# Will this change to a Trainium2 kernel pass its check?

The kernel runs 3 model parts in a row (stable3, qwenmoe, mobilellm) on the 8 cores of one Trainium2 chip. It is written with Tile and Bass and kept as a source tree under src/, which a build step joins into one file. The check builds it, runs it in the instruction-level simulator with the race detector on, and compares the outputs with a reference. The source before the change passes.

## The change

~~~diff
--- a/src/common/consts.py
+++ b/src/common/consts.py
@@ -1,7 +1,7 @@
 import ml_dtypes
 import numpy as np
 from src.common.norms import EPS
-from src.common.types import CORES
+from src.common.types import BF16, CORES, F32
 OWN = 12
 def tables():
     p = np.arange(128)
@@ -11,6 +11,14 @@
 def picks():
     t, i, core = np.arange(8 * OWN)[None, :, None], np.arange(OWN)[None, None, :], np.arange(CORES)[:, None, None]
     return t == OWN * (core // 2) + i
+def buffers(a, extra):
+    a.add("consts", (128, sum(t.shape[1] for t in (tables() | extra).values())), BF16, "start", "end")
+    a.add("picks", (8 * OWN, OWN), BF16, "start", "end")
+    a.add("ones", (128, 128), BF16, "start", "end")
+    a.add("ones32", (128, 128), F32, "start", "q_gate_up")
+    a.add("one", (128, 1), F32, "start", "end")
+    a.add("eps", (128, 1), F32, "start", "end")
+    a.bank("warm_ps", (128, 512), F32, 3)
 class Consts:
     def __init__(self, k, extra):
         self.k, self.at = k, {}
--- a/src/common/exchange.py
+++ b/src/common/exchange.py
@@ -1,6 +1,6 @@
 from src.common.types import EVERY_CORE
 class Exchange:
-    def __init__(self, k, out, stream=None):
+    def __init__(self, k, out, stream):
         self.k, self.out = k, out
         self.block = k.tc.collective(replica_groups=EVERY_CORE, shared_outs=[out], sems=1, stream=stream)
         self.cc = self.block.__enter__()
--- a/src/common/gains.py
+++ b/src/common/gains.py
@@ -1,4 +1,4 @@
-from src.common.types import BF16
+from src.common.types import BF16, F32
 VECTORS = [("stable3_g_m", 20, 5), ("stable3_b_m", 20, 5), ("qwenmoe_g_m", 16, 16), ("mobilellm_g_a", 9, 3), ("mobilellm_g_m", 9, 3)]
 COLUMNS = sum(n for _, n, _ in VECTORS)
 def load(k):
@@ -21,6 +21,8 @@
         at += n
     raise KeyError(name)
 def buffers(a):
+    a.add("gains", (128, COLUMNS), F32, "s_norm", "end")
+    a.bank("gains_ps", (128, COLUMNS), F32, 5)
     for name, n, step in VECTORS:
         a.add(f"raw_{name}", (n // step, 128 * step), BF16, "start", "s_norm")
 
--- a/src/mobilellm/finish.py
+++ b/src/mobilellm/finish.py
@@ -5,7 +5,7 @@
     parts = k.buf("m_parts")
     exchange.send(k.buf("m_part")[:], lambda r: parts[:, r, :, :])
 def run(k):
-    keep_warm(k, 5)
+    keep_warm(k, 2)
     with Section(k, "m_finish") as s:
         nc, own, parts, yT, y = k.nc, k.buf("m_part"), k.buf("m_parts"), k.buf("m_yT"), k.buf("m_y")
         ps = k.bank("m_y_ps")
--- a/src/mobilellm/mlp.py
+++ b/src/mobilellm/mlp.py
@@ -6,12 +6,12 @@
 from src.common.types import ACT
 from src.common.views import steps
 from src.mobilellm.config import BATCH, FC, HALVES, K, SEQS, STEP, WIDTH
-def run(k):
+def run(k, meanwhile):
     with Section(k, "m_mlp", banks=(2, 3, 4, 5, 6, 7)) as s:
         x = [k.bank(f"m_x3_ps{i}") for i, (lo, hi) in enumerate(HALVES)]
         summed = add_pairs(k, s, x)
         h_done, sq_done = norm(k, s, x, summed)
-        down(k, s, products(k, s, h_done, sq_done))
+        down(k, s, products(k, s, h_done, sq_done, meanwhile))
 def add_pairs(k, s, x):
     zs, done = k.buf("m_zs"), []
     for ps, (lo, hi) in zip(x, HALVES):
@@ -33,7 +33,7 @@
     for ps, (lo, hi) in zip(x, HALVES):
         s.mark("act", nc.scalar.copy(x3[:, lo:hi, :], ps[:]))
     return h_done, sq_done
-def products(k, s, h_done, sq_done):
+def products(k, s, h_done, sq_done, meanwhile):
     nc, h, t, r, sq = k.nc, k.buf("m_h"), k.buf("m_t"), k.buf("m_r3"), k.buf("m_sq3")
     ss, ready = k.bank("m_ss3_ps"), {}
     ps = {name: k.bank(f"m_{name}_ps") for name, bank in (("gate", 7), ("up", 4))}
@@ -47,6 +47,7 @@
                 total = s.mark("pe", accumulate(k, ss[:], [(k.const.ones[:], sq[:, j, :]) for j in range(K)]))
         ready[name] = s.mark("pe", mm)
         s.free(w, ready[name])
+    meanwhile(s)
     s.wait("dve", total)
     s.wait("dve", inverse_root_by_steps(k, s, r[:, 0, :], ss[:], WIDTH, r[:, 1, :], r[:, 2, :]))
     factor = r[:, 0, :].unsqueeze(1).to_broadcast([128, FC, BATCH])
--- a/src/mobilellm/plan.py
+++ b/src/mobilellm/plan.py
@@ -79,6 +79,6 @@
     views = (lambda t: t[0:E, 0:GROUP, :], lambda t: t[E : 2 * E, 0:GROUP, :], lambda t: t[0:E, GROUP:, :])
     return [Load("m_wo", (128, CHUNKS, WIDTH), BF16, [(view, w[h]) for h, view in enumerate(views)])]
 SHAPES = {"gate": (128, K, HIDDEN), "up": (128, K, HIDDEN), "down": (128, FC, WIDTH)}
-def mlp(k, names):
-    return [Load(f"m_w{n}", SHAPES[n], BF16, [(by_step, rows(k, f"w_{n}"))]) for n in names]
+def mlp(k):
+    return [Load(f"m_w{n}", SHAPES[n], BF16, [(by_step, rows(k, f"w_{n}"))]) for n in SHAPES]
 
--- a/src/schedule.py
+++ b/src/schedule.py
@@ -18,29 +18,20 @@
 import src.stable3.norm as s_norm
 import src.stable3.plan as s_plan
 from src.common.arena import Arena
-from src.common.consts import Consts
 from src.common.exchange import Spread
-from src.common import gains, norms
+from src.common import consts, gains, norms
 from src.common.kernel import Kernel
 from src.common.stream import Stream
 from src.common.to_first import Gather
-from src.common.types import BF16, ENGINE, F32
+from src.common.types import ENGINE
 STAGES = ["start", "s_norm", "s_gate_up", "s_down", "s_hand", "q_norm", "q_gate_up", "q_down", "q_hand", "m_attn", "m_out", "m_mlp", "m_finish", "end"]
 RING = 136 * 1024
 LIMIT = 207 * 1024
 ORDERED = {ENGINE.PE, ENGINE.Activation, ENGINE.DVE, ENGINE.Pool, ENGINE.SP}
 def plan():
     a = Arena(STAGES, RING, LIMIT)
-    a.add("consts", (128, 128 + 12 + 128 + 512 + 12 + 256), BF16, "start", "end")
-    a.add("picks", (96, 12), BF16, "start", "end")
-    a.add("ones32", (128, 128), F32, "start", "q_gate_up")
-    a.add("one", (128, 1), F32, "start", "end")
-    a.add("eps", (128, 1), F32, "start", "end")
+    consts.buffers(a, m_tables.tables())
     gains.buffers(a)
-    a.bank("gains_ps", (128, gains.COLUMNS), F32, 5)
-    a.bank("warm_ps", (128, 512), F32, 3)
-    a.add("gains", (128, gains.COLUMNS), F32, "s_norm", "end")
-    a.add("ones", (128, 128), BF16, "start", "end")
     s_plan.buffers(a)
     q_plan.buffers(a)
     m_plan.buffers(a)
@@ -50,69 +41,67 @@
     k = Kernel(tc, ins, outs, plan())
     with tc.tile_pool(name="sbuf", bufs=1) as k.sbuf, tc.psum_pool(name="psum", bufs=1) as k.psum, tc.manual_schedule(engines=ORDERED):
         k.stream = Stream(k, 0, RING)
-        load = k.stream.load
-        s_norm.load(k)
-        k.pid = k.nc.gpsimd.partition_id()
-        gains.load(k)
-        k.const = Consts(k, m_tables.tables())
-        load(s_plan.gate_up(k))
-        q_enter.load(k)
-        s_hand.load(k)
-        m_enter.load(k)
-        parts = Spread(k, k.buf("s_recv")[0:96, :])
-        norms.use_roots(k)
-        s_norm.run(k)
-        gains.run(k)
-        s_norm.transpose(k)
-        q_enter.gates(k)
-        s_gate_up.run(k)
-        norms.use_roots(k)
-        load(s_plan.down(k))
-        s_down.run(k)
-        s_hand.scatter(k, parts)
-        rows = Spread(k, k.buf("q_y0")[:], stream="second")
-        load(m_plan.cache(k, "k"))
-        load(q_plan.gate_up(k, 0) + q_plan.gate_up(k, 1))
-        s_hand.spread(k, rows)
-        m_cache.run(k)
-        parts = Spread(k, k.buf("q_recv")[:])
-        m_enter.rotation(k)
-        q_norm.run(k)
-        q_gate_up.run(k, 0)
-        q_gate_up.run(k, 1)
-        for x in (2, 3):
-            load(q_plan.gate_up(k, x))
-            q_gate_up.run(k, x)
-        load(q_plan.down(k, "down", 0, 1152))
-        norms.use_roots(k)
-        q_down.first(k)
-        load(m_plan.qk(k))
-        q_hand.send(k, parts)
-        halves = Spread(k, k.buf("m_zs")[:], stream="second")
-        m_enter.clear(k)
-        load(m_plan.cache(k, "v"))
-        load(m_plan.v(k))
-        load(m_plan.out(k))
-        q_down.Rest(k, 0).run()
-        q_down.Rest(k, 1).run()
-        third = q_down.Rest(k, 2)
-        m_attention.run(k, q_hand.hand_over(k, m_config.STEP), third.products)
-        load(m_plan.mlp(k, ("gate", "up")))
-        load(q_plan.down(k, "late", 1152, 2048))
-        load(m_plan.mlp(k, ("down",)))
-        s_hand.store(k, k.buf("q_y0"))
-        m_attention.send(k, halves)
-        rest = Spread(k, k.buf("q_recv2")[:], stream="rows")
-        third.copy_out()
-        q_down.Rest(k, 3).run()
-        q_down.Rest(k, 4).run()
-        q_hand.scatter_rows(k, rest)
-        last = Gather(k, k.buf("m_parts")[:])
-        m_mlp.run(k)
-        m_finish.send(k, last)
-        rest = Gather(k, k.buf("q_y1")[:], stream="rows")
-        q_hand.rows(k)
-        q_hand.send_rows(k, rest)
-        m_finish.run(k)
-        q_hand.store(k)
+        begin(k)
+        stable3(k)
+        parts = qwenmoe(k)
+        mobilellm(k, parts)
+def begin(k):
+    s_norm.load(k)
+    k.pid = k.nc.gpsimd.partition_id()
+    gains.load(k)
+    k.const = consts.Consts(k, m_tables.tables())
+    k.stream.load(s_plan.gate_up(k))
+    q_enter.load(k)
+    s_hand.load(k)
+    m_enter.load(k)
+def stable3(k):
+    sums = Spread(k, k.buf("s_recv")[0:96, :], "sums")
+    norms.use_roots(k)
+    s_norm.run(k)
+    gains.run(k)
+    s_norm.transpose(k)
+    q_enter.gates(k)
+    s_gate_up.run(k)
+    norms.use_roots(k)
+    k.stream.load(s_plan.down(k))
+    s_down.run(k)
+    s_hand.scatter(k, sums)
+    rows = Spread(k, k.buf("q_y0")[:], "rows")
+    k.stream.load(m_plan.cache(k, "k") + q_plan.gate_up(k, 0) + q_plan.gate_up(k, 1))
+    s_hand.spread(k, rows)
+    m_cache.run(k)
+    m_enter.rotation(k)
+def qwenmoe(k):
+    sums = Spread(k, k.buf("q_recv")[:], "sums")
+    q_norm.run(k)
+    for x in range(4):
+        k.stream.load(q_plan.gate_up(k, x) if x > 1 else [])
+        q_gate_up.run(k, x)
+    k.stream.load(q_plan.down(k, "down", 0, 1152))
+    norms.use_roots(k)
+    q_down.first(k)
+    k.stream.load(m_plan.qk(k))
+    q_hand.send(k, sums)
+    return [q_down.Rest(k, n) for n in range(5)]
+def mobilellm(k, rest):
+    halves = Spread(k, k.buf("m_zs")[:], "rows")
+    m_enter.clear(k)
+    k.stream.load(m_plan.cache(k, "v") + m_plan.v(k) + m_plan.out(k))
+    rest[0].run()
+    rest[1].run()
+    m_attention.run(k, q_hand.hand_over(k, m_config.STEP), rest[2].products)
+    k.stream.load(q_plan.down(k, "late", 1152, 2048) + m_plan.mlp(k))
+    s_hand.store(k, k.buf("q_y0"))
+    m_attention.send(k, halves)
+    parts = Gather(k, k.buf("m_parts")[:], "sums")
+    rest[2].copy_out()
+    rest[3].run()
+    m_mlp.run(k, rest[4].products)
+    m_finish.send(k, parts)
+    rest[4].copy_out()
+    q_hand.scatter_rows(k, Spread(k, k.buf("q_recv2")[:], "output"))
+    q_hand.rows(k)
+    q_hand.send_rows(k, Gather(k, k.buf("q_y1")[:], "output"))
+    m_finish.run(k)
+    q_hand.store(k)
 
~~~

## Review

The change regroups src/schedule.py into the functions begin, stable3, qwenmoe and mobilellm, renames collective streams to sums, rows and output, and moves the last Rest products into m_mlp. This look asks how q_down.Rest in src/qwenmoe/down.py uses banks and sections, since its products now run inside the m_mlp section.

~~~text
$ cat -n src/qwenmoe/down.py | sed -n '1,42p'
1	from src.common.section import Section
2	from src.qwenmoe.config import BANK, CHUNKS, PARTS, PASS_ON, SPANS
3	LAST = len(CHUNKS) - 1
4	def rows(c):
5	    return PARTS[CHUNKS[c][1]][1]
6	def weights(k, name, c):
7	    return k.stream["q_{}{}_{}".format(name, *CHUNKS[c])]
8	def first(k):
9	    with Section(k, "q_first") as s:
10	        twice, part = k.buf("q_twice"), k.buf("q_part")
11	        banks = [k.bank(f"q_first_ps{n}") for n in range(PASS_ON // BANK)]
12	        ready = []
13	        for c in range(LAST + 1):
14	            w = weights(k, "down", c)
15	            for n, ps in enumerate(banks):
16	                mm = k.nc.tensor.matmul(ps[:], twice[0 : rows(c), c, :], w[:, n * BANK : (n + 1) * BANK], start=c == 0, stop=c == LAST)
17	                ready += [s.mark("pe", mm)] if c == LAST else []
18	        for n, ps in enumerate(banks):
19	            lane = ("dve", "act")[n % 2]
20	            s.wait(lane, ready[n])
21	            s.mark(lane, k.evac(part[:, n * BANK : (n + 1) * BANK], ps[:], lane))
22	class Rest:
23	    def __init__(self, k, n):
24	        self.k, self.n = k, n
25	        self.name, self.at, self.to, self.width = SPANS[n]
26	        self.lane, self.tile = ("dve", "act")[n % 2], None
27	    def products(self, s):
28	        k, hidT = self.k, self.k.buf("q_hidT")
29	        self.tile = k.bank(f"q_rest_ps{self.n}")
30	        for c in range(LAST + 1):
31	            w = weights(k, self.name, c)[:, self.at : self.at + self.width]
32	            mm = k.nc.tensor.matmul(self.tile[:], hidT[0 : rows(c), c, :], w, start=c == 0, stop=c == LAST)
33	        return s.mark("pe", mm)
34	    def out(self, s, *marks):
35	        s.wait(self.lane, *marks)
36	        s.mark(self.lane, self.k.evac(self.k.buf("q_rest")[:, self.to : self.to + self.width], self.k.touch(self.tile)[:], self.lane))
37	    def run(self):
38	        with Section(self.k, f"q_rest{self.n}") as s:
39	            self.out(s, self.products(s))
40	    def copy_out(self):
41	        with Section(self.k, f"q_rest{self.n}_out") as s:
42	            self.out(s)
~~~

Rest.products takes bank q_rest_ps{n}. This look asks which banks m_mlp uses around the new meanwhile call.

~~~text
$ cat -n src/mobilellm/mlp.py | sed -n '1,69p'
1	from src.common import rows
2	from src.common.gains import columns
3	from src.common.matmul import accumulate
4	from src.common.norms import inverse_root_by_steps
5	from src.common.section import Section
6	from src.common.types import ACT
7	from src.common.views import steps
8	from src.mobilellm.config import BATCH, FC, HALVES, K, SEQS, STEP, WIDTH
9	def run(k):
10	    with Section(k, "m_mlp", banks=(2, 3, 4, 5, 6, 7)) as s:
11	        x = [k.bank(f"m_x3_ps{i}") for i, (lo, hi) in enumerate(HALVES)]
12	        summed = add_pairs(k, s, x)
13	        h_done, sq_done = norm(k, s, x, summed)
14	        down(k, s, products(k, s, h_done, sq_done))
15	def add_pairs(k, s, x):
16	    zs, done = k.buf("m_zs"), []
17	    for ps, (lo, hi) in zip(x, HALVES):
18	        out = steps(ps[:, 0, 0:1], (SEQS, 4), (BATCH, hi - lo), (1, SEQS))
19	        halves = [steps(zs[:, half, lo, 0:1], (2 * K * SEQS, 4), (SEQS, hi - lo), (1, SEQS)) for half in (0, 1)]
20	        done.append(s.mark("pe", accumulate(k, out, [(k.const.ident, half) for half in halves])))
21	    return done
22	def norm(k, s, x, summed):
23	    nc, h, sq, x3, g = k.nc, k.buf("m_h"), k.buf("m_sq3"), k.buf("m_x3"), columns(k, "mobilellm_g_m")
24	    h_done, sq_done = [None, None], [None, None]
25	    for turn in range(2):
26	        mine, other = turn, 1 - turn
27	        (lo, hi), (lo2, hi2) = HALVES[mine], HALVES[other]
28	        s.wait("dve", summed[mine], *[m for m in (sq_done[mine],) if m])
29	        s.wait("act", summed[other], *[m for m in (h_done[other],) if m])
30	        h_done[mine] = s.mark("dve", nc.vector.tensor_mul(h[:, lo:hi, :], x[mine][:], g[:, lo:hi].unsqueeze(2).to_broadcast([128, hi - lo, BATCH])))
31	        sq_done[other] = s.mark("act", nc.scalar.activation(sq[:, lo2:hi2, :], x[other][:], ACT.Square))
32	    s.wait("act", *h_done)
33	    for ps, (lo, hi) in zip(x, HALVES):
34	        s.mark("act", nc.scalar.copy(x3[:, lo:hi, :], ps[:]))
35	    return h_done, sq_done
36	def products(k, s, h_done, sq_done):
37	    nc, h, t, r, sq = k.nc, k.buf("m_h"), k.buf("m_t"), k.buf("m_r3"), k.buf("m_sq3")
38	    ss, ready = k.bank("m_ss3_ps"), {}
39	    ps = {name: k.bank(f"m_{name}_ps") for name, bank in (("gate", 7), ("up", 4))}
40	    s.wait("pe", *h_done)
41	    for name in ("gate", "up"):
42	        w = k.stream[f"m_w{name}"]
43	        for c in range(FC):
44	            mm = accumulate(k, ps[name][:, c, :], [(w[:, j, rows.columns(c, STEP)], h[:, j, :]) for j in range(K)])
45	            if (name, c) == ("gate", 0):
46	                s.wait("pe", *sq_done)
47	                total = s.mark("pe", accumulate(k, ss[:], [(k.const.ones[:], sq[:, j, :]) for j in range(K)]))
48	        ready[name] = s.mark("pe", mm)
49	        s.free(w, ready[name])
50	    s.wait("dve", total)
51	    s.wait("dve", inverse_root_by_steps(k, s, r[:, 0, :], ss[:], WIDTH, r[:, 1, :], r[:, 2, :]))
52	    factor = r[:, 0, :].unsqueeze(1).to_broadcast([128, FC, BATCH])
53	    for i, name in enumerate(("gate", "up")):
54	        s.wait("dve", ready[name])
55	        scaled = s.mark("dve", nc.vector.tensor_mul(t[:, i, :, :], ps[name][:], factor))
56	        if name == "gate":
57	            s.wait("act", scaled)
58	            silu = s.mark("act", nc.scalar.activation(t[:, 2, :, :], t[:, 0, :, :], ACT.Silu))
59	    s.wait("dve", scaled, silu)
60	    return s.mark("dve", nc.vector.tensor_mul(k.buf("m_hidT")[:], t[:, 1, :, :], t[:, 2, :, :]))
61	def down(k, s, hid_done):
62	    hidT, w, part = k.buf("m_hidT"), k.stream["m_wdown"], k.buf("m_part")
63	    s.wait("pe", hid_done)
64	    for i, ((lo, hi), lane) in enumerate(zip(HALVES, ("act", "dve"))):
65	        ps = k.bank(f"m_down_ps{i}")
66	        for j in range(lo, hi):
67	            mm = accumulate(k, ps[:, j - lo, :], [(w[:, c, rows.columns(j, STEP)], hidT[:, c, :]) for c in range(FC)])
68	        s.wait(lane, s.mark("pe", mm))
69	        s.mark(lane, k.evac(part[:, lo:hi, :], ps[:], lane))
~~~

The products of Rest write a bank named q_rest_ps{n} and read q_hidT and streamed weights. This look asks where src/qwenmoe/plan.py places those banks and buffers, and until which stage they live.

~~~text
$ cat -n src/qwenmoe/plan.py | sed -n '1,49p'
1	from src.common import turn
2	from src.common.stream import Load
3	from src.common.types import BF16, F32
4	from src.qwenmoe.config import BANK, BLOCK, BLOCKS, CHUNKS, EXPERTS, K, LOADS, OWN, PARTS, PASS_ON, SPANS, STEP, TOKENS, WIDTH
5	def buffers(a):
6	    a.add("q_gates16", (TOKENS, EXPERTS), BF16, "start", "s_gate_up")
7	    a.add("q_gates", (128, EXPERTS, TOKENS), F32, "s_norm", "q_gate_up")
8	    a.add("q_y0", (TOKENS, 2560), BF16, "s_hand", "end")
9	    a.add("q_sq", (TOKENS, WIDTH), BF16, "q_norm", "q_gate_up")
10	    a.add("q_stat", (TOKENS, 4), F32, "q_norm", "q_gate_up")
11	    a.add("q_diagonal", (TOKENS, TOKENS), F32, "q_norm", "q_gate_up")
12	    a.add("q_r", (128, BLOCKS, TOKENS), F32, "q_norm", "q_gate_up")
13	    turn.buffers(a, "q_xT", K, TOKENS, "q_norm", "q_gate_up")
14	    for i in range(2):
15	        a.add(f"q_gate{i}", (128, len(PARTS), TOKENS), F32, "q_gate_up", "q_gate_up")
16	        a.add(f"q_sg{i}", (128, len(PARTS), TOKENS), F32, "q_gate_up", "q_gate_up")
17	        a.add(f"q_up{i}", (128, len(PARTS), TOKENS), F32, "q_gate_up", "q_gate_up")
18	    a.add("q_hidT", (128, len(CHUNKS), TOKENS), BF16, "q_gate_up", "m_out")
19	    a.add("q_twice", (128, len(CHUNKS), TOKENS), BF16, "q_gate_up", "q_down")
20	    a.add("q_part", (TOKENS, PASS_ON), BF16, "q_down", "q_hand")
21	    a.add("q_recv", (TOKENS, PASS_ON), BF16, "start", "q_hand")
22	    a.add("q_rest", (TOKENS, WIDTH), BF16, "q_hand", "m_finish")
23	    a.add("q_recv2", (TOKENS, WIDTH), BF16, "m_out", "m_finish")
24	    a.add("q_own", (OWN, WIDTH), BF16, "m_out", "end")
25	    a.add("q_y1", (TOKENS, WIDTH), BF16, "q_hand", "end")
26	    a.bank("q_r_ps", (128, TOKENS), F32, 4)
27	    a.bank("q_gates_ps", (128, EXPERTS, TOKENS), F32, 5)
28	    for i, name in enumerate(("gate", "up")):
29	        a.bank(f"q_{name}_ps", (128, len(PARTS), TOKENS), F32, i, 2 + i, i, 2 + i)
30	    a.bank("q_first_ps", (TOKENS, BANK), F32, 5, 6, 7)
31	    for n, (bank, span) in enumerate(zip((0, 1, 1, 0, 1), SPANS)):
32	        a.bank(f"q_rest_ps{n}", (TOKENS, span[3]), F32, bank)
33	    a.bank("q_sum_ps", (128, PASS_ON // 128, 12), F32, 0)
34	    a.bank("q_row_ps", (OWN, 512), F32, 0, 1, 0, 1, 0)
35	def gate_up(k, x):
36	    out, n = [], K // LOADS[x]
37	    for name, shared in (("gate", "w_sg"), ("up", "w_su")):
38	        w = k.ins[f"qwenmoe_w_{name}"][x, :, :] if x < EXPERTS else k.ins[f"qwenmoe_{shared}"][:, :]
39	        w = w.rearrange("(p r) f -> p r f", r=STEP)
40	        for s in range(LOADS[x]):
41	            out.append(Load(f"q_{name}{x}_{s}", (128, n, BLOCK), BF16, [(lambda t: t[:], w[:, s * n : (s + 1) * n, :])]))
42	    return out
43	def down(k, name, lo, hi):
44	    out = []
45	    for x, part in CHUNKS:
46	        first, n = PARTS[part]
47	        src = k.ins["qwenmoe_w_down"][x, :, lo:hi] if x < EXPERTS else k.ins["qwenmoe_w_sd"][:, lo:hi]
48	        out.append(Load(f"q_{name}{x}_{part}", (n, hi - lo), BF16, [(lambda t: t[:], src[first : first + n, :])]))
49	    return out
~~~

The m_mlp section names banks 2 to 7 in the change. This look asks where src/mobilellm/plan.py places the banks and buffers of the m_ stages, and whether any of them collides with the q_rest banks.

~~~text
$ cat -n src/mobilellm/plan.py | sed -n '1,80p'
1	from src.common.stream import Load
2	from src.common.types import BF16, F32
3	from src.mobilellm.config import BATCH, CHUNKS, E, FC, GROUP, HALVES, HEAD_PAIRS, HEADS, HIDDEN, J, K, KV, ROWS, S4, S8, SEQS, SPAN, STEP, UNITS, WIDTH
4	def buffers(a):
5	    a.add("m_angle16", (1, 2, 128), BF16, "start", "s_hand")
6	    a.add("m_angle", (128, 2), F32, "s_hand", "s_hand")
7	    a.add("m_turn", (128, 2, 128), BF16, "s_hand", "m_attn")
8	    a.add("m_turn32", (128, 2, 128), F32, "s_hand", "s_hand")
9	    a.add("m_qb", (128, UNITS, 128), BF16, "start", "m_attn")
10	    a.add("m_kT", (128, UNITS, SPAN + 1), BF16, "s_hand", "m_attn")
11	    a.add("m_xg", (128, K, SEQS), BF16, "m_attn", "m_attn")
12	    a.add("m_sq", (128, K, SEQS), BF16, "m_attn", "m_attn")
13	    a.add("m_half", (128, K, SEQS), F32, "m_attn", "m_out")
14	    a.add("m_r", (128, SEQS), F32, "m_attn", "m_attn")
15	    a.add("m_rv", (SEQS, 1), F32, "m_attn", "m_attn")
16	    a.add("m_qk", (128, len(HEAD_PAIRS), SEQS), BF16, "m_attn", "m_attn")
17	    a.add("m_v", (SEQS, KV, 2, E), BF16, "m_attn", "m_attn")
18	    a.add("m_stat", (128, 2), F32, "m_attn", "m_attn")
19	    a.add("m_e", (128, SPAN), F32, "m_attn", "m_attn")
20	    a.add("m_p", (128, J, 2, S4), BF16, "start", "m_attn")
21	    a.add("m_pn", (128, SEQS), BF16, "start", "m_attn")
22	    a.add("m_pT", (S8, J, ROWS), BF16, "m_attn", "m_attn")
23	    a.add("m_pnT", (SEQS, ROWS), BF16, "m_attn", "m_attn")
24	    a.add("m_mix", (128, SEQS * HEADS), BF16, "m_attn", "m_attn")
25	    a.add("m_mixT", (128, CHUNKS, SEQS), BF16, "m_attn", "m_out")
26	    a.add("m_z", (128, K, SEQS), BF16, "m_attn", "m_out")
27	    a.add("m_zs", (128, 8, K, SEQS), BF16, "start", "m_mlp")
28	    a.add("m_h", (128, K, BATCH), BF16, "m_mlp", "m_mlp")
29	    a.add("m_sq3", (128, K, BATCH), BF16, "m_mlp", "m_mlp")
30	    a.add("m_x3", (128, K, BATCH), F32, "m_mlp", "m_finish")
31	    a.add("m_r3", (128, 3, BATCH), F32, "m_mlp", "m_mlp")
32	    a.add("m_t", (128, 3, FC, BATCH), F32, "m_mlp", "m_mlp")
33	    a.add("m_hidT", (128, FC, BATCH), BF16, "m_mlp", "m_mlp")
34	    a.add("m_part", (128, K, BATCH), BF16, "m_mlp", "m_finish")
35	    a.add("m_parts", (128, 8, K, BATCH), BF16, "q_hand", "m_finish")
36	    a.add("m_yT", (128, K, BATCH), BF16, "m_finish", "m_finish")
37	    a.add("m_y", (BATCH, WIDTH), BF16, "m_finish", "m_finish")
38	    banks(a)
39	def banks(a):
40	    a.bank("m_angle_ps", (128, 2), F32, 5)
41	    a.bank("m_cache_ps", (128, UNITS // 2, 2, S4), BF16, 6, 7, 6, 7)
42	    a.bank("m_ss_ps", (128, SEQS), F32, 5)
43	    a.bank("m_qk_ps", (128, len(HEAD_PAIRS), SEQS), F32, 6)
44	    a.bank("m_turn_ps", (128, HEADS + KV, SEQS), F32, 5)
45	    a.bank("m_rv_ps", (SEQS, 1), F32, 2)
46	    a.bank("m_v_ps", (SEQS, KV * E), F32, 6)
47	    a.bank("m_scores_ps", (128, SPAN), F32, 4)
48	    a.bank("m_pT_ps", (S8, J // 2, ROWS), BF16, 5, 7)
49	    a.bank("m_pnT_ps", (SEQS, ROWS), BF16, 3)
50	    a.bank("m_mix_ps", (128, 2, SEQS, HEADS), F32, 4)
51	    a.bank("m_fold_ps", (128, CHUNKS, SEQS), F32, 7)
52	    a.bank("m_out_ps", (128, K, SEQS), F32, 5)
53	    for i, (lo, hi) in enumerate(HALVES):
54	        a.bank(f"m_x3_ps{i}", (128, hi - lo, BATCH), F32, 5 + i)
55	        a.bank(f"m_down_ps{i}", (128, hi - lo, BATCH), F32, 3 + i)
56	    a.bank("m_ss3_ps", (128, BATCH), F32, 2)
57	    a.bank("m_gate_ps", (128, FC, BATCH), F32, 7)
58	    a.bank("m_up_ps", (128, FC, BATCH), F32, 4)
59	    a.bank("m_y_ps", (128, K, BATCH), F32, 4)
60	    a.bank("m_rows_ps", (BATCH, 128, STEP), F32, 5, 6, 7)
61	def cache(k, name):
62	    src = k.ins[f"mobilellm_{name}_past"][:, :, :, :].rearrange("b h (s j) e -> s (b h) (j e)", j=J)
63	    pieces = []
64	    for u in range(0, UNITS, UNITS // 2):
65	        for w in range(2):
66	            view = lambda t, w=w, u=u: t[w * S4 : (w + 1) * S4, u : u + UNITS // 2, :]
67	            pieces.append((view, src[:, w * UNITS + u : w * UNITS + u + UNITS // 2, :]))
68	    return [Load(f"m_{name}raw", (S8, UNITS, J * E), BF16, pieces)]
69	def rows(k, name):
70	    return k.ins[f"mobilellm_{name}"][:, :].rearrange("(s p r) f -> p s r f", p=128, r=STEP)
71	def by_step(t):
72	    return t[:].rearrange("p (s r) f -> p s r f", r=STEP)
73	def qk(k):
74	    return [Load(f"m_w{n}", (128, K, heads * E), BF16, [(by_step, rows(k, f"w_{n}"))]) for n, heads in (("q", HEADS), ("k", KV))]
75	def v(k):
76	    return [Load("m_wv", (128, K, KV * E), BF16, [(by_step, rows(k, "w_v"))])]
77	def out(k):
78	    w = k.ins["mobilellm_w_o"][:, :].rearrange("(h g e) d -> h e g d", h=KV, g=GROUP)
79	    views = (lambda t: t[0:E, 0:GROUP, :], lambda t: t[E : 2 * E, 0:GROUP, :], lambda t: t[0:E, GROUP:, :])
80	    return [Load("m_wo", (128, CHUNKS, WIDTH), BF16, [(view, w[h]) for h, view in enumerate(views)])]
~~~

The earlier lines use k.bank, k.buf and k.touch without showing them. This look asks how src/common/kernel.py allocates, caches and touches tiles for a section.

~~~text
$ cat -n src/common/kernel.py | sed -n '1,30p'
1	import concourse.bass as bass
2	from src.common.arena import BANK
3	from src.common.types import LANES
4	class Kernel:
5	    def __init__(self, tc, ins, outs, arena):
6	        self.tc, self.nc, self.ins, self.outs, self.arena = tc, tc.nc, ins, outs, arena
7	        self.sbuf = self.psum = self.const = self.stream = self.pid = None
8	        self.tiles, self.turn = {}, 0
9	        self.touched = self.section = None
10	        self.lanes = {lane: tc.alloc_semaphore(f"lane_{lane}") for lane in LANES}
11	        self.ds = bass.ds
12	    def touch(self, tile):
13	        if self.touched is not None:
14	            self.touched[id(tile)] = tile
15	        return tile
16	    def buf(self, name):
17	        if name not in self.tiles:
18	            shape, dtype, _, _ = self.arena.want[name]
19	            self.tiles[name] = self.sbuf.tile(list(shape), dtype, name=name, offset=self.arena.at[name])
20	        return self.touch(self.tiles[name])
21	    def bank(self, name):
22	        shape, dtype, bank = self.arena.psum[name]
23	        if self.section and bank in self.section.banks:
24	            return self.section.view(bank, shape, dtype)
25	        return self.touch(self.psum.tile(list(shape), dtype, name=name, offset=bank * BANK))
26	    def evac(self, out, in_, engine=None):
27	        self.turn += 1
28	        if (engine or ("dve", "act")[self.turn % 2]) == "dve":
29	            return self.nc.vector.tensor_copy(out, in_)
30	        return self.nc.scalar.copy(out, in_)
~~~

Buffers are declared through a.add with stages, banks through a.bank with bank numbers. This look asks how src/common/arena.py assigns offsets, since the change reorders the add calls and moves them between functions.

~~~text
$ cat -n src/common/arena.py | sed -n '1,37p'
1	from src.common.types import SIZE
2	BANK = 2048
3	BANKS = 8
4	STEP = 32
5	def per_partition(shape, dtype):
6	    n = SIZE[dtype]
7	    for d in shape[1:]:
8	        n *= d
9	    return n
10	class Arena:
11	    def __init__(self, stages, base, limit):
12	        self.order = {name: i for i, name in enumerate(stages)}
13	        self.base, self.limit = base, limit
14	        self.want, self.at, self.psum = {}, {}, {}
15	    def add(self, name, shape, dtype, first, last):
16	        assert name not in self.want, name
17	        span = (self.order[first], self.order[last])
18	        assert span[0] <= span[1], name
19	        size = -(-per_partition(shape, dtype) // STEP) * STEP
20	        self.want[name] = (shape, dtype, span, size)
21	    def bank(self, name, shape, dtype, *numbers):
22	        assert per_partition(shape, dtype) <= BANK and all(0 <= n < BANKS for n in numbers), name
23	        for i, n in enumerate(numbers):
24	            self.psum[name if len(numbers) == 1 else f"{name}{i}"] = (shape, dtype, n)
25	    def solve(self):
26	        placed = []
27	        for name, (_, _, span, size) in sorted(self.want.items(), key=lambda x: (-x[1][3], x[1][2])):
28	            busy = sorted((lo, hi) for lo, hi, s in placed if s[0] <= span[1] and span[0] <= s[1])
29	            at = self.base
30	            for lo, hi in busy:
31	                if at + size <= lo:
32	                    break
33	                at = max(at, hi)
34	            assert at + size <= self.limit, f"{name}: {at + size} bytes of {self.limit}"
35	            self.at[name] = at
36	            placed.append((at, at + size, span))
37	        return max(hi for _, hi, _ in placed)
~~~

Hazards: q_hidT ends at m_out yet is read in m_mlp; bank 1; stream names; arena placement. What does q_down configuration fix?

~~~text
$ cat -n src/qwenmoe/config.py | sed -n '1,14p'
1	TOKENS = 96
2	WIDTH = 2048
3	EXPERTS = 3
4	BLOCK = 352
5	BLOCKS = EXPERTS + 1
6	K = WIDTH // 128
7	STEP = 16
8	LOADS = (1, 1, 1, 1)
9	PARTS = [(0, 112), (112, 112), (224, 128)]
10	CHUNKS = [(x, part) for x in range(BLOCKS) for part in range(len(PARTS))]
11	PASS_ON = 1152
12	BANK = 384
13	SPANS = [("down", n * 384, n * 384, 384) for n in range(3)] + [("late", n * 448, 1152 + n * 448, 448) for n in range(2)]
14	OWN = 12
~~~

For the q_hidT hazard the sizes of the m_ buffers are needed. This look asks which numeric values src/mobilellm/config.py gives to K, BATCH, FC, HIDDEN, WIDTH and the others.

~~~text
$ cat -n src/mobilellm/config.py | sed -n '1,25p'
1	BATCH = 48
2	WIDTH = 1152
3	K = WIDTH // 128
4	HALVES = ((0, 5), (5, K))
5	STEP = 3
6	SEQS = 12
7	HALF = SEQS // 2
8	KV = 3
9	GROUP = 3
10	HEADS = KV * GROUP
11	E = 64
12	PAST = 192
13	HIDDEN = 384
14	FC = HIDDEN // 128
15	SCALE = 0.125
16	CACHES = SEQS * KV
17	UNITS = CACHES // 2
18	ROW = 64
19	ROWS = ROW + HALF * HEADS
20	S4, J = 48, 4
21	S8 = 2 * S4
22	SPAN = PAST + 1
23	CHUNKS = 6
24	HEAD_PAIRS = [("q", 0), ("q", 128), ("q", 256), ("q", 384), ("q", 448), ("k", 0), ("k", 64)]
25	TURNS = [(0, 0, 4, 0, 2), (1, 0, 4, 1, 2), (1, 4, 1, 8, 1), (0, 5, 1, 9, 1), (1, 5, 2, 10, 1)]
~~~

Arena.solve places larger buffers first, so a stable3 buffer larger than q_hidT whose stages overlap those of q_hidT may shift its place. This look asks which buffers src/stable3/plan.py declares, with which stages.

~~~text
$ cat -n src/stable3/plan.py | sed -n '1,33p'
1	from src.common import turn
2	from src.common.stream import Load
3	from src.common.types import BF16, F32
4	from src.stable3.config import BANK, CHUNKS, HIDDEN, K, PIECES, SPLIT, STEP, TOKENS, WIDTH
5	def buffers(a):
6	    a.add("s_x", (TOKENS, WIDTH), BF16, "start", "s_norm")
7	    a.add("s_c", (TOKENS, WIDTH), BF16, "s_norm", "s_norm")
8	    a.add("s_stats", (TOKENS, 5, 6), F32, "s_norm", "s_norm")
9	    a.add("s_mean", (TOKENS, 2), F32, "s_norm", "s_norm")
10	    a.add("s_root", (TOKENS, 2), F32, "s_norm", "s_norm")
11	    turn.buffers(a, "s_hT", K, TOKENS, "s_norm", "s_gate_up")
12	    a.add("s_sg", (128, len(CHUNKS), TOKENS), F32, "s_gate_up", "s_gate_up")
13	    a.add("s_hidT", (128, len(CHUNKS), TOKENS), BF16, "s_gate_up", "s_down")
14	    a.add("s_part", (TOKENS, WIDTH), BF16, "s_down", "s_hand")
15	    a.add("s_recv", (128, WIDTH), BF16, "start", "s_hand")
16	    a.add("s_own", (128, SPLIT), BF16, "s_hand", "end")
17	    for i, name in enumerate(("gate", "up")):
18	        a.bank(f"s_{name}_ps", (128, 5, TOKENS), F32, 2 * i, 2 * i + 1)
19	    a.bank("s_down_ps", (TOKENS, BANK), F32, 3, 4, 5, 6, 7)
20	    a.bank("s_row_ps", (128, SPLIT // PIECES), F32, 0, 1, 2, 3)
21	def gate_up(k):
22	    out, step = [], 128 * STEP
23	    for s in range(K // STEP):
24	        for name in ("gate", "up"):
25	            src = k.ins[f"stable3_w_{name}"][s * step : (s + 1) * step, :].rearrange("(p r) f -> p r f", r=STEP)
26	            out.append(Load(f"s_{name}{s}", (128, STEP, HIDDEN), BF16, [(lambda t: t[:], src)]))
27	    return out
28	def down(k):
29	    out = []
30	    for c, (first, n) in enumerate(CHUNKS):
31	        src = k.ins["stable3_w_down"][first : first + n, :]
32	        out.append(Load(f"s_down{c}", (n, WIDTH), BF16, [(lambda t: t[:], src)]))
33	    return out
~~~

The stable3 buffer shapes are written with names from a configuration file. This look asks which numbers src/stable3/config.py gives to them.

~~~text
$ cat -n src/stable3/config.py | sed -n '1,13p'
1	TOKENS = 96
2	WIDTH = 2560
3	HIDDEN = 864
4	K = WIDTH // 128
5	STEP = 5
6	CHUNKS = [(0, 128), (128, 128), (256, 128), (384, 128), (512, 112), (624, 112), (736, 128)]
7	PASS_ON = 2048
8	BANK = 512
9	BANKS = WIDTH // BANK
10	OWN = 12
11	SPLIT = WIDTH // 2
12	UPPER = 64
13	PIECES = 4
~~~

With the printed sizes, q_hidT (2304 bytes) and m_x3 (1728 bytes) both start 13920 bytes above RING. The q_hidT overlap needs Tile's rule for a tile placed at an offset where another tile still has readers. This look asks which lines of the docs folder describe tiles placed by offset, or tiles used after their bytes go to another tile.

~~~text
$ grep -rnE 'offset=N|placed tile|tile_critical\(|done=' docs
(library or docs, not printed)
~~~

The grep pointed to docs/trainium-docs/programming-models/02-tile.md, line 48, on overlapping offsets: a first write waits for earlier tiles on the bytes. This look asks where the same page treats deadlock, releases and collective streams.

~~~text
$ grep -rnE '[Dd]eadlock|stream=|last use|implicit release' docs/trainium-docs/programming-models/02-tile.md
(library or docs, not printed)
~~~

The lines of docs/trainium-docs/programming-models/02-tile.md that name a deadlock at the compile include line 62 for a single instruction whose input tile and output tile lie on the same bytes, and line 206 for a manual schedule in which the pool slot an instruction needs can be freed only further down on its own engine. The streams hazard stays open, since no library line on stream names was read. What does the check print for q_hidT against m_sq3 and m_x3 inside m_mlp?

## Verdict

1. The change moves rest[4].products into m_mlp (mlp.py), before m_mlp's factor steps; previously it ran before m_mlp.run. Those products read q_hidT (down.py 28-32), which qwenmoe/plan.py line 18 keeps until m_out.
2. Arena.solve lets m_mlp buffers reuse those bytes. Above the base, q_hidT lies at 13920 to 16224 (after m_parts, 7008 + 6912; 2304 bytes). m_x3 (m_mlp to m_finish, 1728 bytes) gets 13920 to 15648, and m_sq3 (864) gets 15648 to 16512. Before, the last reader of q_hidT stood ahead of both.
3. norm (mlp.py 31, 34) writes m_sq3 and m_x3 on act. The PE matmuls that read q_hidT now follow in the same section, behind PE's wait for sq_done at line 46, so q_hidT has uses left when buffers on its bytes are first written. This is the heaviest risk.
4. Banks: q_rest_ps4 is bank 1 (qwenmoe/plan.py line 31), outside m_mlp's banks 2 to 7; rest[2] copies out earlier. Closed.
5. Stream names: open, weighed as likely harmless.

Forecast: deadlock.

## The check

~~~text
tile_stack_stable3_qwenmoe_mobilellm.py: 43 modules, 1285 lines
E   concourse.bass_interp.DeadlockException: Deadlock detected!
E   Tile m_sq3_2076 (needed by I-3303, InstRemoteWaitInc from src/common/section.py:10) is waiting for a slot of tag 'offset=154912 bytes=864 bufs=1 align_bytes=32' of pool 'sbuf' (bufs=1); live tiles on the bytes of that tag's free slots: q_hidT_919.
E   If tiles on the same bytes must be live at the same time, give one of them other bytes, for example with offset= or a larger ring window.
Core 0 deadlocked waiting for tile slot m_sq3_2076 (space=SB, bytes=110592, tag=Some("offset=154912 bytes=864 bufs=1 align_bytes=32_sbuf_95")) in I-3303
(cores stuck: [0]; every core's waits and its program are in check.log)
1 failed
~~~

## Finding the cause

The check printed a deadlock: m_sq3 waits for its slot while q_hidT is live on those bytes. The printed offset 154912 is 139264 + 15648, the place that the verdict gives to m_sq3. Which lines of src/ name q_hidT, m_sq3 or m_x3?

~~~text
$ grep -rnE 'q_hidT|m_sq3|"m_x3"' src
src/qwenmoe/down.py:28:        k, hidT = self.k, self.k.buf("q_hidT")
src/qwenmoe/plan.py:18:    a.add("q_hidT", (128, len(CHUNKS), TOKENS), BF16, "q_gate_up", "m_out")
src/qwenmoe/gate_up.py:10:        hidT, twice = (k.buf(name)[:, x * n : (x + 1) * n, :] for name in ("q_hidT", "q_twice"))
src/qwenmoe/gate_up.py:35:        s.free(k.buf("q_hidT"), hid, copied)
src/mobilellm/mlp.py:23:    nc, h, sq, x3, g = k.nc, k.buf("m_h"), k.buf("m_sq3"), k.buf("m_x3"), columns(k, "mobilellm_g_m")
src/mobilellm/mlp.py:37:    nc, h, t, r, sq = k.nc, k.buf("m_h"), k.buf("m_t"), k.buf("m_r3"), k.buf("m_sq3")
src/mobilellm/plan.py:29:    a.add("m_sq3", (128, K, BATCH), BF16, "m_mlp", "m_mlp")
src/mobilellm/plan.py:30:    a.add("m_x3", (128, K, BATCH), F32, "m_mlp", "m_finish")
src/mobilellm/finish.py:16:        s.wait("pe", s.mark("dve", nc.vector.tensor_add(yT[:], ps[:], k.buf("m_x3")[:])))
~~~

This look asks whether check.log names further live tiles or waits beside m_sq3 and q_hidT.

~~~text
$ grep -rnE 'waiting for a slot|waiting for tile slot|live tiles|m_x3|q_hidT' check.log
1239:Core 0 deadlocked waiting for tile slot m_sq3_2076 (space=SB, bytes=110592, tag=Some("offset=154912 bytes=864 bufs=1 align_bytes=32_sbuf_95")) in instruction I-3303
2338:I-1050: DVE TensorTensor no_sync_deps=[I-1049] out=[sym_ap(q_hidT_919)] in=[sym_ap(q_up0_1043), sym_ap(q_sg0_918)] op=AluOpType.mult  update:S[lane_dve]++1 layer=timed_kernel
2340:I-1052:  PL TensorCopy no_sync_deps=[I-1051] out=[sym_ap(q_twice_920)] in=[sym_ap(q_hidT_919)]  update:S[lane_pool]++1 layer=timed_kernel
2341:I-1053:  PL TensorCopy no_sync_deps=[I-1052] out=[sym_ap(q_twice_920)] in=[sym_ap(q_hidT_919)]  update:S[lane_pool]++1 layer=timed_kernel
2451:I-1171: DVE TensorTensor no_sync_deps=[I-1170] out=[sym_ap(q_hidT_919)] in=[sym_ap(q_up1_1162), sym_ap(q_sg1_1062)] op=AluOpType.mult  update:S[lane_dve]++1 layer=timed_kernel
2453:I-1173:  PL TensorCopy no_sync_deps=[I-1172] out=[sym_ap(q_twice_920)] in=[sym_ap(q_hidT_919)]  update:S[lane_pool]++1 layer=timed_kernel
2454:I-1174:  PL TensorCopy no_sync_deps=[I-1173] out=[sym_ap(q_twice_920)] in=[sym_ap(q_hidT_919)]  update:S[lane_pool]++1 layer=timed_kernel
2570:I-1298: DVE TensorTensor no_sync_deps=[I-1297] out=[sym_ap(q_hidT_919)] in=[sym_ap(q_up0_1043), sym_ap(q_sg0_918)] op=AluOpType.mult  update:S[lane_dve]++1 layer=timed_kernel
2572:I-1300:  PL TensorCopy no_sync_deps=[I-1299] out=[sym_ap(q_twice_920)] in=[sym_ap(q_hidT_919)]  update:S[lane_pool]++1 layer=timed_kernel
2573:I-1301:  PL TensorCopy no_sync_deps=[I-1300] out=[sym_ap(q_twice_920)] in=[sym_ap(q_hidT_919)]  update:S[lane_pool]++1 layer=timed_kernel
2689:I-1425: DVE TensorTensor no_sync_deps=[I-1424] out=[sym_ap(q_hidT_919)] in=[sym_ap(q_up1_1162), sym_ap(q_sg1_1062)] op=AluOpType.mult  update:S[lane_dve]++1 layer=timed_kernel
2691:I-1427:  PL TensorCopy no_sync_deps=[I-1426] out=[sym_ap(q_twice_920)] in=[sym_ap(q_hidT_919)]  update:S[lane_pool]++1 layer=timed_kernel
2692:I-1428:  PL TensorCopy no_sync_deps=[I-1427] out=[sym_ap(q_twice_920)] in=[sym_ap(q_hidT_919)]  update:S[lane_pool]++1 layer=timed_kernel
2800:I-1588:  PE Matmult out=[sym_ap(q_rest_ps0_1587)] in=[sym_ap(q_down0_0_1434), sym_ap(q_hidT_919)] start_tensor_calc=True stop_tensor_calc=False tile_size=(128, 128) tile_position=(0, 0)  layer=timed_kernel
2801:I-1589:  PE Matmult no_sync_deps=[I-1588] out=[sym_ap(q_rest_ps0_1587)] in=[sym_ap(q_down0_1_1439), sym_ap(q_hidT_919)] start_tensor_calc=False stop_tensor_calc=False tile_size=(128, 128) tile_position=(0, 0)  layer=timed_kernel
2802:I-1590:  PE Matmult no_sync_deps=[I-1589] out=[sym_ap(q_rest_ps0_1587)] in=[sym_ap(q_down0_2_1444), sym_ap(q_hidT_919)] start_tensor_calc=False stop_tensor_calc=False tile_size=(128, 128) tile_position=(0, 0)  layer=timed_kernel
2803:I-1591:  PE Matmult no_sync_deps=[I-1590] out=[sym_ap(q_rest_ps0_1587)] in=[sym_ap(q_down1_0_1449), sym_ap(q_hidT_919)] start_tensor_calc=False stop_tensor_calc=False tile_size=(128, 128) tile_position=(0, 0)  layer=timed_kernel
[cut]
~~~

The greps showed that q_hidT is declared in src/qwenmoe/plan.py line 18 until m_out, used in src/qwenmoe/gate_up.py lines 10 and 35, and taken by Rest.products in src/qwenmoe/down.py line 28; the printed part of check.log names one blocked slot, m_sq3. Does a lifetime of q_hidT until m_mlp, the stage in which the change reads it, let the build and the run finish?

The message names m_sq3 waiting for its slot at offset 154912 while q_hidT is live on those bytes. src/qwenmoe/plan.py line 18 ends q_hidT at m_out, so Arena.solve gives its bytes to m_mlp buffers. The change in src/schedule.py, m_mlp.run(k, rest[4].products), and the line meanwhile(s) in src/mobilellm/mlp.py move the last products, which read q_hidT (src/qwenmoe/down.py lines 28 to 32), into the m_mlp section. In that section m_sq3 is written before meanwhile(s), and the matmuls that read q_hidT come later in the same section. The message names I-3303, from src/common/section.py:10, as needing m_sq3.

~~~diff
--- a/src/qwenmoe/plan.py
+++ b/src/qwenmoe/plan.py
@@ -15,7 +15,7 @@
         a.add(f"q_gate{i}", (128, len(PARTS), TOKENS), F32, "q_gate_up", "q_gate_up")
         a.add(f"q_sg{i}", (128, len(PARTS), TOKENS), F32, "q_gate_up", "q_gate_up")
         a.add(f"q_up{i}", (128, len(PARTS), TOKENS), F32, "q_gate_up", "q_gate_up")
-    a.add("q_hidT", (128, len(CHUNKS), TOKENS), BF16, "q_gate_up", "m_out")
+    a.add("q_hidT", (128, len(CHUNKS), TOKENS), BF16, "q_gate_up", "m_mlp")
     a.add("q_twice", (128, len(CHUNKS), TOKENS), BF16, "q_gate_up", "q_down")
     a.add("q_part", (TOKENS, PASS_ON), BF16, "q_down", "q_hand")
     a.add("q_recv", (TOKENS, PASS_ON), BF16, "start", "q_hand")
~~~

The arena should still fit, since m_x3 and m_part can take the bytes that q_recv and q_part leave after q_hand. The build should find no cycle and the check should likely pass, with the collective streams the remaining unread risk.

~~~text
tile_stack_stable3_qwenmoe_mobilellm.py: 43 modules, 1285 lines
Relative error of output 0 in the simulator: 3.004e-03
Relative error of output 1 in the simulator: 4.413e-03
Relative error of output 2 in the simulator: 5.823e-03
1 passed
~~~

## Why

The change passes rest[4].products to m_mlp.run, so q_hidT is read inside the m_mlp section, while src/qwenmoe/plan.py still ended its lifetime at m_out. Arena.solve could thus place m_sq3, a buffer of stage m_mlp, on bytes of q_hidT. The build stopped with a deadlock of Tile's scheduler: m_sq3, needed by I-3303 from src/common/section.py:10, waited for a slot on whose bytes q_hidT was live. Extending q_hidT to m_mlp, the single edit, made the check pass. The runs do not isolate whether the PE wait for sq_done took part.

To carry away: in these versions the build went through while the last reader of q_hidT ran ahead of m_mlp or its declared lifetime included m_mlp, and deadlocked when that reader moved into m_mlp with the lifetime unchanged.

Read before the verdict: src/qwenmoe/down.py:1-42, src/mobilellm/mlp.py:1-69, src/qwenmoe/plan.py:1-49, src/mobilellm/plan.py:1-80, src/common/kernel.py:1-30, src/common/arena.py:1-37, src/qwenmoe/config.py:1-14, src/mobilellm/config.py:1-25, src/stable3/plan.py:1-33, src/stable3/config.py:1-13.
